# Will this change to a Trainium2 kernel pass its check?

The kernel runs 3 model parts in a row (persimmon, moonl, qwen317) on the 8 cores of one Trainium2 chip. It is written with Tile and Bass and kept as a source tree under src/, which a build step joins into one file. The check builds it, runs it in the instruction-level simulator with the race detector on, and compares the outputs with a reference. The source before the change passes.

## The change

~~~diff
--- a/src/common/job.py
+++ b/src/common/job.py
@@ -11,33 +11,23 @@
         self.P, self.V, self.A, self.G = (Clock(tc, f"{n}_count") for n in ("pe", "dve", "act", "pool"))
         self.mem = Arena(nc)
         self.early, self.late = tc.alloc_semaphore("section_open"), tc.alloc_semaphore("section_result")
-        self.aside = tc.alloc_semaphore("loads_aside")
         self.stream = Stream(self, depth=12)
         self.exchange = Exchange(self)
         self.rank, self.rank_on_act = self.sp.partition_id(), self.act.partition_id()
         self.done, self.results = None, []
     @contextmanager
     def section(self):
-        self.soon, self.results = (self.early, 1), []
-        self.done = {self.soon: [], (self.late, 1): []}
+        self.done, self.results = {(self.early, 1): [], (self.late, 1): []}, []
         with self.tc.tile_critical(done=self.done):
             self.pe.nop().then_inc(self.early, 1)
             yield
             hold(self.pool, *self.results)
             self.pool.nop().then_inc(self.late, 1)
         self.done = None
-    @contextmanager
-    def loads_aside(self):
-        self.soon = (self.aside, 1)
-        self.done = {self.soon: []}
-        with self.tc.tile_critical(done=self.done):
-            self.sp.nop().then_inc(self.aside, 1)
-            yield
-        self.done = None
     def send_rows(self, tile):
         return getattr(self.mem, f"send{tile % 3}")
     def touch(self, *tensors):
-        listed = self.done[self.soon]
+        listed = self.done[self.early, 1]
         for t in tensors:
             if all(t.name != x.name for x in listed):
                 listed.append(t[:])
--- a/src/ending.py
+++ b/src/ending.py
@@ -6,17 +6,8 @@
 def cover(job):
     m = job.mem
     job.key_marks = [None] * 8
-    def part(which, read):
-        prepare.flip_keys(job, range(8 * which, 8 * which + 8), m.ring(2, 3))
-        if which:
-            prepare.clear(job, [read])
-    return part
-def store_y0(job):
-    pages = persimmon_tail.pages(job)
-    job.exchange.to_first(pages)
-    with job.tc.If(job.rank < 1):
-        job.exchange.store(job.outs[0], pages, range(len(pages)))
-def run(job, projected):
+    return lambda which: prepare.flip_keys(job, range(8 * which, 8 * which + 8), m.ring(2, 3))
+def run(job, projected, attended):
     m, x = job.mem, job.exchange
     banks, sum_banks, flip_bank = m.ring(0, 1, 2, 3), m.ring(6, 7), m.banks[4]
     gate_up = mlp.GateUp(job)
@@ -27,23 +18,26 @@
                 copies, _ = mlp.down(job, t, out, banks, gate_up.ready)
                 job.result([out], copies)
             x.scatter(getattr(m, f"recv{t}")[:, :WIDTH], out[:, :WIDTH])
-    store_y0(job)
-    with job.loads_aside():
-        qwen317_plan.load_weights(job, [projected])
+    pages = persimmon_tail.pages(job)
+    x.to_first(pages)
     job.act.preload_act_table_set("silu_and_others")
     with job.section():
         gated = gate_up.blocks(1, range(HIDDEN_BLOCKS))
         job.result([m.tokens1], [gated])
+        qwen317_plan.load_weights(job, [projected])
         prepare.tables(job)
+    with job.tc.If(job.rank < 1):
+        x.store(job.outs[0], pages, range(len(pages)))
     down(4, 3)
     with job.section():
-        gate_up.blocks(0, range(2))
+        gate_up.blocks(0, range(3))
         tail.rows_out(job, 1, sum_banks, only=4)
     x.stack_rows(m.recv5[:, :WIDTH], m.yrows1[16:32, :])
     with job.section():
-        gated = gate_up.blocks(0, range(2, HIDDEN_BLOCKS))
+        gated = gate_up.blocks(0, range(3, HIDDEN_BLOCKS))
         job.result([m.tokens0], [gated])
         qwen317_plan.load_values(job, [gated])
+        prepare.clear(job, [attended])
         job.act.preload_act_table_set("natural_log_exp_and_others")
         normed = enter.pick(job, m.recv5, banks)
     down(0)
--- a/src/moonl/program.py
+++ b/src/moonl/program.py
@@ -1,7 +1,7 @@
 from src.common.attend import finish
 from src.moonl import enter, middle
 from src.moonl.config import WIDTH
-def attention_and_middle(job, order, units, steps, cover):
+def attention_and_middle(job, order, steps, cover):
     m, x = job.mem, job.exchange
     for t in order:
         with job.section():
@@ -13,9 +13,9 @@
         with job.section():
             normed = middle.norm_rows(job, half, m.ring(0, 1))
             if part:
-                cover(0, units.read)
+                cover(0)
             own, _ = enter.flip(job, half, m.middle_normed, normed, "moonl_g_m", m.banks[4:6])
         x.gather(getattr(m, f"tokens{half}")[:], own[:])
     with job.section():
-        cover(1, units.read)
+        cover(1)
 
--- a/src/persimmon/plan.py
+++ b/src/persimmon/plan.py
@@ -54,8 +54,8 @@
     put("flipped1", (128, 16, 48), BF16, 195072, (0, 4))
     put("rows0", (48, 2048), BF16, 196608, (0, 11))
     put("rows1", (48, 2048), BF16, 200704, (0, 11))
-    for t in range(6):
-        put(f"page{t}", (128, 2048), BF16, 49152 + 4096 * t, (9, 9))
+    for t, at in enumerate((39936, 45056, 124160, 173056, 98304, 102400)):
+        put(f"page{t}", (128, 2048), BF16, at, (9, 9))
     put("table16", (128, 560), BF16, 204800, (0, 11))
     put("vec_cols", (128, 128), F32, 205920, (0, 11))
     put("bias_rows", (33, 2048), BF16, 206432, (0, 7))
--- a/src/qwen317/plan.py
+++ b/src/qwen317/plan.py
@@ -13,8 +13,8 @@
     put("wqkv3", (128, 16, 512), BF16, 57344, (10, 11))
     put("wo3", (128, 2, 2048), BF16, 49152, (10, 11))
     put("vcache", (128, 16, 4, 128), BF16, 73728, (10, 11))
-    put("spread_q", (128, 16, 32), BF16, 98304, (9, 11))
-    put("spread_p", (128, 4, 16, 32), BF16, 99328, (9, 11))
+    put("spread_q", (128, 16, 32), BF16, 98304, (10, 11))
+    put("spread_p", (128, 4, 16, 32), BF16, 99328, (10, 11))
     put("gain3", (32, 2, 128), BF16, 206432, (8, 11))
     put("angles3", (32, 2, 64), BF16, 206944, (8, 11))
     put("turn3", (32, 2, 2, 128), F32, 207200, (8, 11))
--- a/src/schedule.py
+++ b/src/schedule.py
@@ -21,6 +21,6 @@
         with job.exchange.block([t[:] for t in buffers], sends=35):
             persimmon_program.attention_and_up(job, own, steps, raised)
             units, steps, projected = handover.down_and_entry(job, TILES)
-            moonl_program.attention_and_middle(job, TILES, units, steps, ending.cover(job))
-            ending.run(job, projected)
+            moonl_program.attention_and_middle(job, TILES, steps, ending.cover(job))
+            ending.run(job, projected, units.read)
 
~~~

## Review

No result is printed yet; the diff moves the page store past a section in src/ending.py, moves prepare.clear and load_weights, and drops the loads_aside block. In the source before the change, which calls stand in run and in what order do pages, to_first, store_y0 and the later sections follow each other?

~~~text
$ cat -n src/ending.py | sed -n '1,75p'
1	from src.moonl import mlp, tail
2	from src.moonl.config import HIDDEN_BLOCKS, WIDTH
3	from src.persimmon import tail as persimmon_tail
4	from src.qwen317 import attend, enter, finish, prepare, project
5	from src.qwen317 import plan as qwen317_plan
6	def cover(job):
7	    m = job.mem
8	    job.key_marks = [None] * 8
9	    def part(which, read):
10	        prepare.flip_keys(job, range(8 * which, 8 * which + 8), m.ring(2, 3))
11	        if which:
12	            prepare.clear(job, [read])
13	    return part
14	def store_y0(job):
15	    pages = persimmon_tail.pages(job)
16	    job.exchange.to_first(pages)
17	    with job.tc.If(job.rank < 1):
18	        job.exchange.store(job.outs[0], pages, range(len(pages)))
19	def run(job, projected):
20	    m, x = job.mem, job.exchange
21	    banks, sum_banks, flip_bank = m.ring(0, 1, 2, 3), m.ring(6, 7), m.banks[4]
22	    gate_up = mlp.GateUp(job)
23	    def down(*tiles):
24	        for t in tiles:
25	            out = job.send_rows(t)
26	            with job.section():
27	                copies, _ = mlp.down(job, t, out, banks, gate_up.ready)
28	                job.result([out], copies)
29	            x.scatter(getattr(m, f"recv{t}")[:, :WIDTH], out[:, :WIDTH])
30	    store_y0(job)
31	    with job.loads_aside():
32	        qwen317_plan.load_weights(job, [projected])
33	    job.act.preload_act_table_set("silu_and_others")
34	    with job.section():
35	        gated = gate_up.blocks(1, range(HIDDEN_BLOCKS))
36	        job.result([m.tokens1], [gated])
37	        prepare.tables(job)
38	    down(4, 3)
39	    with job.section():
40	        gate_up.blocks(0, range(2))
41	        tail.rows_out(job, 1, sum_banks, only=4)
42	    x.stack_rows(m.recv5[:, :WIDTH], m.yrows1[16:32, :])
43	    with job.section():
44	        gated = gate_up.blocks(0, range(2, HIDDEN_BLOCKS))
45	        job.result([m.tokens0], [gated])
46	        qwen317_plan.load_values(job, [gated])
47	        job.act.preload_act_table_set("natural_log_exp_and_others")
48	        normed = enter.pick(job, m.recv5, banks)
49	    down(0)
50	    with job.section():
51	        enter.flip(job, normed, flip_bank)
52	        project.project(job, m.banks[5])
53	    down(1, 2)
54	    with job.section():
55	        tail.rows_out(job, 1, sum_banks)
56	    with job.section():
57	        scored = attend.scores(job, m.banks[6], flip_bank)
58	        softened = attend.soften(job, m.banks[6], scored)
59	        tail.rows_out(job, 0, m.ring(5, 7))
60	    x.to_first(tail.pages(job, range(5)))
61	    with job.section():
62	        mixed = attend.values(job, m.banks[7], flip_bank, softened)
63	        finish.product(job, mixed, banks, m.y3)
64	    x.stack_rows(m.partials3[:], m.y3[:])
65	    with job.tc.If(job.rank < 1):
66	        x.store(job.outs[1], tail.pages(job, range(5)), range(5))
67	    with job.section():
68	        finish.total(job, m.partials3, banks)
69	    with job.tc.If(job.rank < 1):
70	        job.sp.dma_start(job.outs[2][:, :], m.y2[:])
~~~

Pages go through to_first and a guarded store at line 30, before the loads_aside block of lines 31-32; tables stands in the section of lines 34-37. Following the exchange calls of the diff, how does src/common/exchange.py place to_first and store, on which engine and with which semaphores and waits?

~~~text
$ cat -n src/common/exchange.py | sed -n '1,80p'
1	from contextlib import contextmanager
2	from concourse import mybir
3	from concourse.replica_groups import get_cc_xor_peer_info
4	CORES = 8
5	ALL = [list(range(CORES))]
6	class Exchange:
7	    def __init__(self, job):
8	        self.job, self.call, self.used = job, None, 0
9	    @contextmanager
10	    def block(self, buffers, sends):
11	        with self.job.tc.collective(replica_groups=ALL, sems=sends, shared_outs=buffers) as self.call:
12	            self.used = 0
13	            yield
14	    def send(self, dst, src, **pattern):
15	        sem = self.call.sems[self.used]
16	        self.used += 1
17	        count = self.call.remote_dma_broadcast_einops(dst, src, remote_sem=sem, **pattern)
18	        self.call.wait_inc(sem, count, acquire=[dst])
19	    def scatter(self, dst, src):
20	        self.send(dst, src, rearrange="R (S i) n -> S (R i) n")
21	    def gather(self, dst, src):
22	        self.send(dst, src, repeat="R p k i -> S p R k i")
23	    def stack_rows(self, dst, src):
24	        self.send(dst, src, repeat="R p n -> S (R p) n")
25	    def to_first(self, pages):
26	        sem = self.call.sems[self.used]
27	        self.used += 1
28	        for arm in self.job.tc.SwitchCoreId([mybir.EngineType.Pool], n=128):
29	            rank = arm.logical % CORES
30	            first = arm.logical - rank
31	            if rank:
32	                peer = get_cc_xor_peer_info(arm.logical, rank)
33	                to = dict(pid=peer.peer_pid, routing_id=peer.peer_routing_id, dma_engine_mask=peer.peer_dma_mask)
34	                for page, rows in pages:
35	                    self.call.remote_dma(page[16 * rank : 16 * rank + 16, :], rows, remote_sem=sem, **to)
36	            else:
37	                masks = [get_cc_xor_peer_info(first + r, r).peer_dma_mask for r in range(1, CORES)]
38	                count = len(pages) * sum(m.bit_count() for m in masks)
39	                self.call.wait_inc(sem, count, acquire=[page[:] for page, _ in pages])
40	    def store(self, out, pages, tiles):
41	        for t, (page, rows) in zip(tiles, pages):
42	            self.job.sp.dma_start(out[128 * t : 128 * t + 16, :], rows)
43	            self.job.sp.dma_start(out[128 * t + 16 : 128 * t + 128, :], page[16:, :])
~~~

The ending order is known from src/ending.py lines 30-37. The diff narrows the phases of spread_q and spread_p to begin at 10 and puts pages at 98304 and 102400. Which tiles of src/qwen317/plan.py lie at which bytes and phases, and what does load_weights write and after what wait?

~~~text
$ cat -n src/qwen317/plan.py | sed -n '1,70p'
1	import numpy as np
2	from src.common.arena import BF16, F32
3	EIGHT = ("core_a", "core_b", "hbm")
4	SHARDS = {
5	    **{f"qwen317_w_{n}": (None, EIGHT) for n in "qkv"},
6	    **{f"qwen317_{n}_past": (None, EIGHT, None, None) for n in "kv"},
7	    "qwen317_w_o": (EIGHT, None),
8	}
9	VECTORS = ["qwen317_g_a"]
10	def place(mem):
11	    put = mem.place
12	    put("kcache", (128, 16, 512), BF16, 106496, (7, 11))
13	    put("wqkv3", (128, 16, 512), BF16, 57344, (10, 11))
14	    put("wo3", (128, 2, 2048), BF16, 49152, (10, 11))
15	    put("vcache", (128, 16, 4, 128), BF16, 73728, (10, 11))
16	    put("spread_q", (128, 16, 32), BF16, 98304, (9, 11))
17	    put("spread_p", (128, 4, 16, 32), BF16, 99328, (9, 11))
18	    put("gain3", (32, 2, 128), BF16, 206432, (8, 11))
19	    put("angles3", (32, 2, 64), BF16, 206944, (8, 11))
20	    put("turn3", (32, 2, 2, 128), F32, 207200, (8, 11))
21	    put("pick", (32, 2), F32, 209248, (8, 11))
22	    put("x3", (16, 2048), BF16, 173056, (11, 11))
23	    put("partials3", (128, 2048), BF16, 24576, (11, 11))
24	    put("h3", (16, 2048), BF16, 122880, (11, 11))
25	    put("y2", (16, 2048), BF16, 193536 - 4096, (11, 11))
26	    put("y3", (16, 2048), BF16, 126976, (11, 11))
27	    put("h3T", (128, 16, 32), BF16, 131072, (11, 11))
28	    put("qk3", (32, 2, 128), F32, 132096, (11, 11))
29	    put("v3", (32, 128), F32, 133120, (11, 11))
30	    put("turned3", (32, 2, 128), F32, 133632, (11, 11))
31	    put("crossed3", (32, 2, 128), F32, 134656, (11, 11))
32	    put("junk3", (32, 128), F32, 135680, (11, 11))
33	    put("qkr3", (32, 2, 128), BF16, 136192, (11, 11))
34	    put("stats3", (32, 16), F32, 136704, (11, 11))
35	    put("p3", (32, 512), BF16, 136768, (11, 11))
36	    put("mix3", (32, 128), F32, 137792, (11, 11))
37	    put("mixr3", (32, 128), BF16, 138304, (11, 11))
38	    put("mixT3", (128, 32), BF16, 138560, (11, 11))
39	def load_keys(job, parts, after):
40	    m = job.mem
41	    job.touch(m.kcache)
42	    src = job.ins["qwen317_k_past"].rearrange("b o (p j) e -> p (b o) (j e)", j=4)
43	    for i in parts:
44	        job.kcache_marks[i] = job.stream.load(m.kcache[:, 4 * i : 4 * i + 4, :], src[:, 4 * i : 4 * i + 4], after)
45	def load_values(job, after):
46	    m = job.mem
47	    job.touch(m.vcache)
48	    src = job.ins["qwen317_v_past"].rearrange("b o (p j) e -> p (b o) j e", j=4)
49	    job.vcache_marks = [job.stream.load(m.vcache[:, 4 * i : 4 * i + 4], src[:, 4 * i : 4 * i + 4], after) for i in range(4)]
50	def load_weights(job, after):
51	    m, load = job.mem, job.stream.load
52	    job.touch(m.wqkv3, m.wo3)
53	    job.wqkv3_marks = []
54	    for n, at, width in (("q", 0, 256), ("k", 256, 128), ("v", 384, 128)):
55	        w = job.ins[f"qwen317_w_{n}"].rearrange("(k p) c -> p k c", p=128)
56	        job.wqkv3_marks.append(load(m.wqkv3[:, :, at : at + width], w, after))
57	    wo = job.ins["qwen317_w_o"].rearrange("(k p) c -> p k c", p=128)
58	    job.wo3_mark = load(m.wo3[:], wo, after)
59	def load_small(job, after):
60	    m, ins, load = job.mem, job.ins, job.stream.load
61	    job.touch(m.gain3, m.angles3, m.pick)
62	    job.small3_marks = []
63	    for j, n in enumerate(("g_qn", "g_kn")):
64	        g = ins[f"qwen317_{n}"].rearrange("(o c) -> o c", o=1).broadcast_to([32, 128])
65	        job.small3_marks.append(load(m.gain3[:, j, :], g, after))
66	    for j, n in enumerate(("cos", "sin")):
67	        job.small3_marks.append(load(m.angles3[:, j, :], ins[f"qwen317_{n}"].broadcast_to([32, 64]), after))
68	    pick = job.nc.inline_tensor((np.arange(32)[:, None] % 2 == np.arange(2)[None, :]).astype(np.float32), name="pick")
69	    job.small3_marks.append(load(m.pick[:], pick[:, :], after))
~~~

In src/qwen317/plan.py the weights fill 49152 to 73728 and spread_q with spread_p fill 98304 to 103424, so the new pages at 98304 and 102400 share bytes with the spreads. In to_first the call of wait_inc that acquires the pages stands in the Pool switch's arm for rank 0. Which tiles of src/moonl/plan.py, whose package the diff touches, lie on the new page bytes and in which phases?

~~~text
$ cat -n src/moonl/plan.py | sed -n '1,75p'
1	import concourse.bass as bass
2	import numpy as np
3	from src.common import attend
4	from src.common.arena import BF16, F32
5	EIGHT, FOUR = ("core_a", "core_b", "hbm"), ("core_a", "core_b")
6	SHARDS = {
7	    "moonl_w_q": (None, FOUR),
8	    "moonl_w_lift": (None, FOUR),
9	    "moonl_w_o": (FOUR, None),
10	    "moonl_w_gate": (None, EIGHT),
11	    "moonl_w_up": (None, EIGHT),
12	    "moonl_w_down": (EIGHT, None),
13	}
14	VECTORS = [f"moonl_{n}" for n in ("g_a", "g_c", "g_m")]
15	def place(mem):
16	    put = mem.place
17	    put("tokens0", (128, 8, 12, 48), BF16, 24576, (5, 9))
18	    put("tokens1", (128, 8, 12, 32), BF16, 33792, (5, 9))
19	    put("latent0", (128, 8, 4, 48), BF16, 39936, (5, 7))
20	    put("latent1", (128, 8, 4, 32), BF16, 43008, (5, 7))
21	    put("v2", (128, 5, 256), BF16, 45056, (7, 8))
22	    put("krT", (128, 5, 128), BF16, 47616, (7, 8))
23	    put("wq2", (128, 12, 384), BF16, 49152, (1, 7))
24	    put("wkv", (128, 12, 448), BF16, 58368, (1, 7))
25	    put("wlift", (128, 3, 512), BF16, 69120, (1, 7))
26	    put("wgu", (128, 12, 1024), BF16, 73728, (5, 9))
27	    put("wo2", (128, 2, 1536), BF16, 98304, (5, 8))
28	    put("wdn2", (128, 4, 1536), BF16, 139264, (7, 10))
29	    put("qnT", (128, 2, 5, 128), BF16, 151552, (7, 8))
30	    put("knT", (128, 2, 5, 128), BF16, 154112, (7, 8))
31	    put("hid2T", (128, 4, 5, 128), BF16, 151552, (9, 10))
32	    put("res20", (48, 1536), F32, 156672, (8, 11))
33	    put("res21", (32, 1536), F32, 164864, (8, 11))
34	    attend.place(mem, "m_", 173056, (8, 8))
35	    put("own0", (128, 12, 48), BF16, 193536, (5, 10))
36	    put("ownlat0", (128, 4, 48), BF16, 194688, (5, 10))
37	    put("own1", (128, 12, 32), BF16, 195072, (5, 10))
38	    put("ownlat1", (128, 4, 32), BF16, 195840, (5, 10))
39	    put("entry_normed", (48, 1536), BF16, 156672, (6, 7))
40	    put("middle_normed", (48, 1536), BF16, 130048, (8, 9))
41	    put("lat32", (48, 128), F32, 104448, (5, 7))
42	    put("latn", (48, 512), BF16, 104960, (5, 7))
43	    put("room3", (128, 8), F32, 210816, (5, 11))
44	    put("own_angles", (48, 2, 2, 32), BF16, 210848, (1, 7))
45	    put("angles2", (128, 2, 5, 32), BF16, 211104, (1, 7))
46	    put("odd_flag", (128, 1), F32, 211744, (0, 8))
47	    put("qrT", (128, 5, 128), BF16, 122880, (7, 8))
48	    put("wide_angles", (128, 2, 5, 128), BF16, 176896, (5, 7))
49	    put("latp", (128, 3, 5, 128), BF16, 173056, (7, 7))
50	    put("qt", (128, 384), F32, 135424, (7, 7))
51	    put("qx", (128, 384), F32, 136960, (7, 7))
52	    put("qraw", (128, 384), BF16, 138496, (7, 7))
53	    put("yrows0", (48, 1536), BF16, 103424, (10, 11))
54	    put("yrows1", (32, 1536), BF16, 177152, (10, 11))
55	    for t in range(5):
56	        put(f"leaf{t}", (128, 1536), BF16, 90112 + 3072 * (t - 3) if t > 2 else 139264 + 3072 * t, (10, 11) if t > 2 else (11, 11))
57	    for i in range(2):
58	        put(f"turn2_{i}", (128, 5, 128), F32, 124160 + 2560 * i, (7, 7))
59	        put(f"silu{i}", (128, 384), F32, 134144 + 1536 * i, (9, 9))
60	def load_projections(job, after):
61	    m, ins, load = job.mem, job.ins, job.stream.load
62	    job.touch(m.wq2, m.wkv, m.wlift, m.angles2, m.own_angles, m.odd_flag)
63	    odd = job.rank % 2
64	    by_block = lambda name: ins[f"moonl_{name}"].rearrange("(k p) c -> p k c", p=128)
65	    job.wkv_mark = load(m.wkv[:], by_block("w_kv"), after)
66	    job.wq2_marks = []
67	    for h in range(2):
68	        for first, width, at in ((0, 128, 128 * h), (128, 64, 256 + 64 * h)):
69	            src = by_block("w_q")[:, :, bass.ds(odd * 192 + (192 * h + first), width)]
70	            job.wq2_marks.append(load(m.wq2[:, :, at : at + width], src, after))
71	    job.wlift_mark = load(m.wlift[:], by_block("w_lift")[:, :, bass.ds(odd * 256, 512)], after)
72	    job.angle2_marks = []
73	    for j, n in enumerate(("cos", "sin")):
74	        src = ins[f"moonl_{n}"]
75	        job.angle2_marks.append(load(m.angles2[:, j], src.rearrange("(t p) c -> p t c", p=128)))
~~~

The qwen317 placement is known, but what the phase pair in each put means is not. The diff changes src/persimmon/plan.py line 57. Which tiles stand around it, at which bytes and phases?

~~~text
$ cat -n src/persimmon/plan.py | sed -n '12,75p'
12	    put = mem.place
13	    put("first0", (128, 8, 16, 48), BF16, 0, (0, 0))
14	    put("first1", (128, 8, 16, 48), BF16, 12288, (0, 0))
15	    put("gathered0", (128, 8, 16, 48), BF16, 24576, (1, 4))
16	    put("gathered1", (128, 8, 16, 48), BF16, 36864, (1, 4))
17	    put("hT", (128, 16, 768), BF16, 24576, (0, 0))
18	    for i in range(6):
19	        put(f"recv{i}", (128, 2048), BF16, 4096 * i, (1, 11))
20	    put("wqkv", (128, 3, 16, 256), BF16, 49152, (0, 0))
21	    put("wup", (128, 16, 1024), BF16, 73728, (0, 4))
22	    put("wdn", (128, 8, 2048), BF16, 106496, (0, 6))
23	    put("wo", (128, 2, 2048), BF16, 139264, (0, 2))
24	    put("qkT", (128, 4, 768), BF16, 147456, (1, 2))
25	    put("v", (128, 6, 256), BF16, 153600, (0, 2))
26	    put("hidT", (128, 8, 6, 128), BF16, 139264, (3, 6))
27	    for i in range(2):
28	        put(f"qk{i}", (128, 8, 64), F32, 156672 + 2048 * i, (0, 0))
29	        put(f"turned{i}", (128, 8, 64), F32, 160768 + 2048 * i, (0, 0))
30	        put(f"squares{i}", (128, 8, 64), F32, 164864 + 2048 * i, (0, 0))
31	        put(f"crossed{i}", (128, 8, 32), F32, 168960 + 1024 * i, (0, 0))
32	        put(f"qkr{i}", (128, 512), BF16, 171008 + 1024 * i, (0, 0))
33	        put(f"qk_sums{i}", (128, 16), F32, 192256 + 64 * i, (0, 0))
34	    put("turn_a", (128, 6, 2, 64), F32, 186112, (0, 0))
35	    put("turn_b", (128, 6, 2, 32), F32, 189184, (0, 0))
36	    put("angles", (128, 2, 6, 16), BF16, 177792, (0, 0))
37	    put("head_gain", (128, 2, 64), F32, 183744, (0, 0))
38	    put("small_rows", (1, 896), BF16, 184256, (0, 0))
39	    put("norm_cols16", (128, 2, 16), BF16, 179968, (0, 0))
40	    put("norm_cols", (128, 2, 16), F32, 180032, (0, 0))
41	    put("qkv_bias", (128, 768), BF16, 190720, (0, 0))
42	    put("normed0", (48, 2048), BF16, 147456, (0, 0))
43	    put("normed1", (48, 2048), BF16, 173056, (0, 0))
44	    put("table32", (128, 560), F32, 181248, (0, 0))
45	    put("vec_rows", (128, 128), BF16, 183488, (0, 0))
46	    put("res0", (48, 2048), F32, 156672, (1, 5))
47	    put("res1", (48, 2048), F32, 164864, (1, 7))
48	    for i in range(2):
49	        put(f"relu{i}", (128, 384), F32, 151552 + 1536 * i, (3, 4))
50	    attend.place(mem, "p_", 173056, (1, 2))
51	    for i in range(3):
52	        put(f"send{i}", (128, 2048), BF16, 181248 + 4096 * i, (1, 10))
53	    put("flipped0", (128, 16, 48), BF16, 193536, (0, 4))
54	    put("flipped1", (128, 16, 48), BF16, 195072, (0, 4))
55	    put("rows0", (48, 2048), BF16, 196608, (0, 11))
56	    put("rows1", (48, 2048), BF16, 200704, (0, 11))
57	    for t in range(6):
58	        put(f"page{t}", (128, 2048), BF16, 49152 + 4096 * t, (9, 9))
59	    put("table16", (128, 560), BF16, 204800, (0, 11))
60	    put("vec_cols", (128, 128), F32, 205920, (0, 11))
61	    put("bias_rows", (33, 2048), BF16, 206432, (0, 7))
62	    put("ones", (33, 128), BF16, 211776, (0, 7))
63	    put("room", (128, 32), F32, 210528, (0, 11))
64	    put("room2", (128, 32), F32, 210656, (0, 11))
65	    put("eps", (128, 2), F32, 210784, (0, 11))
66	def load_inputs(job):
67	    m, ins, load = job.mem, job.ins, job.stream.load
68	    job.touch(m.wqkv, m.norm_cols16)
69	    cols = ((j, ins[f"persimmon_{n}"].rearrange("(p k) -> p k", k=16)) for j, n in enumerate(("g_a", "b_a")))
70	    job.norm_cols_marks = [load(m.norm_cols16[:, j, :], src) for j, src in cols]
71	    job.wqkv_marks = [[], []]
72	    for part in range(2):
73	        for j, n in enumerate("qkv"):
74	            w = ins[f"persimmon_w_{n}"].rearrange("(p k) c -> p k c", k=16)
75	            ks = slice(8 * part, 8 * part + 8)
~~~

The clearing of the spreads is moved in time by the diff while tables keeps its section, and touch loses its soon entry. Which lines in src/ hold spread_q, spread_p, clear, tables, touch and the flip_keys writer?

~~~text
$ grep -rnE 'spread_|def clear|def tables|clear\(|def touch|\.touch\(|soon|phase|def pages|flip_keys|loads_aside|"page|page\{|units|attended|wait_inc|\.early|def hold' src
src/ending.py:10:        prepare.flip_keys(job, range(8 * which, 8 * which + 8), m.ring(2, 3))
src/ending.py:12:            prepare.clear(job, [read])
src/ending.py:31:    with job.loads_aside():
src/handover.py:36:        job.touch(out)
src/handover.py:60:    units = attention.begin(job, projection.marks)
src/handover.py:61:    steps = units.tiles(order, job.send_rows)
src/handover.py:75:    return units, steps, full
src/qwen317/project.py:8:    job.touch(m.h3T, m.wqkv3, m.qk3, m.v3, m.turned3, m.crossed3, m.junk3, m.qkr3, m.stats3, m.turn3, m.pick, bank.pair)
src/qwen317/plan.py:16:    put("spread_q", (128, 16, 32), BF16, 98304, (9, 11))
src/qwen317/plan.py:17:    put("spread_p", (128, 4, 16, 32), BF16, 99328, (9, 11))
src/qwen317/plan.py:41:    job.touch(m.kcache)
src/qwen317/plan.py:47:    job.touch(m.vcache)
src/qwen317/plan.py:52:    job.touch(m.wqkv3, m.wo3)
src/qwen317/plan.py:61:    job.touch(m.gain3, m.angles3, m.pick)
src/qwen317/enter.py:9:    job.touch(m.x3, m.h3, m.stats3, m.table16)
src/qwen317/enter.py:13:        job.touch(bank.pair)
src/qwen317/enter.py:31:    job.touch(m.h3, m.h3T, m.table16, m.vec_cols, bank.pair)
src/qwen317/finish.py:7:    job.touch(m.mixT3, m.wo3)
src/qwen317/finish.py:14:    job.touch(m.x3)
src/qwen317/prepare.py:5:def flip_keys(job, sequences, banks):
src/qwen317/prepare.py:7:    job.touch(m.kcache, m.table16)
src/qwen317/prepare.py:10:        job.touch(bank.pair)
src/qwen317/prepare.py:24:def tables(job):
src/qwen317/prepare.py:26:    job.touch(m.gain3, m.angles3, m.turn3)
src/qwen317/prepare.py:37:def clear(job, after):
src/qwen317/prepare.py:39:    job.touch(m.spread_q, m.spread_p)
src/qwen317/prepare.py:41:    pool.memset(m.spread_q[:], 0.0)
src/qwen317/prepare.py:42:    job.cleared = job.G.tick(pool.memset(m.spread_p[:], 0.0))
src/qwen317/attend.py:13:    job.touch(m.qkr3, m.spread_q, m.kcache, m.junk3, m.stats3, m.table16, bank.pair, flip_bank.pair)
src/qwen317/attend.py:18:    flip_bank.free = job.V.tick(spread(job, m.spread_q[:], flip_bank.b16[:, :ROWS]))
src/qwen317/attend.py:25:        last = pe.matmul(bank.f32[:ROWS, :], m.spread_q[:, b, :], m.kcache[:, b, :], start=b == 0, stop=b == SEQUENCES - 1)
src/qwen317/attend.py:30:    job.touch(m.p3, m.stats3)
src/qwen317/attend.py:45:    job.touch(m.p3, m.spread_p, m.vcache, m.mix3, m.mixr3, m.mixT3, m.v3, m.stats3, m.table16, bank.pair, flip_bank.pair)
src/qwen317/attend.py:54:        flip_bank.free = V.tick(spread(job, m.spread_p[:, j], flip_bank.b16[:, ROWS * j : ROWS * j + ROWS]))
src/qwen317/attend.py:60:            last = pe.matmul(out, m.spread_p[:, j, b, :], m.vcache[:, b, j, :], start=at == 0, stop=at == 63)
src/moonl/tail.py:10:    job.touch(res)
src/moonl/tail.py:13:def pages(job, tiles):
src/moonl/mlp.py:15:        job.touch(m.wgu, m.hid2T, tokens)
src/moonl/mlp.py:20:                job.touch(bank.pair, slot.t)
src/moonl/mlp.py:38:    job.touch(m.hid2T, m.wdn2)
(142 lines in all)
~~~

The grep listed touch lines and put clear's memsets on pool at src/qwen317/prepare.py 41-42, but no phase calls, because its list stopped at 40 of 142. The placements show page4 and page5 over wo2, lat32, latn, the spreads and yrows0. How does Arena treat overlapping tiles and their phases?

~~~text
$ grep -rnE . src/common/arena.py
1:from concourse import mybir
2:from src.common.order import Ring
3:F32, BF16 = mybir.dt.float32, mybir.dt.bfloat16
4:SIZE = {F32: 4, BF16: 2}
5:BASE = 16512
6:BYTES = 212736
7:class Bank:
8:    def __init__(self, pair, half):
9:        self.pair = pair
10:        self.f32 = pair[:, 512 * half : 512 * half + 512]
11:        self.b16 = self.f32.bitcast(BF16)
12:        self.free = None
13:class Arena:
14:    def __init__(self, nc):
15:        self.nc, self.placed, self.mem = nc, [], {}
16:        self.slab = nc.alloc_sbuf_tensor("slab", [128, BYTES], mybir.dt.uint8)
17:        self.pairs = [nc.alloc_psum_tensor(f"pair{i}", [128, 1024], F32) for i in range(4)]
18:        self.banks = [Bank(self.pairs[i // 2], i % 2) for i in range(8)]
19:    def place(self, name, shape, dtype, at, phases):
20:        size = SIZE[dtype]
21:        for n in shape[1:]:
22:            size *= n
23:        assert at % 32 == 0 and at + size <= BYTES, (name, at, size)
24:        for other, lo, hi, first, last in self.placed:
25:            apart = at >= hi or lo >= at + size or phases[0] > last or first > phases[1]
26:            assert apart, f"{name} at {at}+{size} meets {other} at {lo}..{hi}"
27:        self.placed.append((name, at, at + size, *phases))
28:        self.mem[name] = self.nc.alloc_sbuf_tensor_at(name, list(shape), dtype, offset=BASE + at)
29:        return self.mem[name]
30:    def __getattr__(self, name):
31:        return self.__dict__["mem"][name]
32:    def numbered(self, name, numbers):
33:        return [self.mem[f"{name}{i}"] for i in numbers]
34:    def ring(self, *numbers):
35:        return Ring(self.banks[i] for i in numbers)
~~~

Arena.place asserts byte overlap only against the stated phases and the names are separate allocations in one slab, so it orders no instruction. The diff keeps exchange.block with buffers in src/schedule.py. Which tiles are in buffers, and what encloses attention, ending.run and the pages?

~~~text
$ cat -n src/schedule.py | sed -n '1,30p'
1	from src import ending, handover
2	from src.moonl import plan as moonl_plan
3	from src.moonl import program as moonl_program
4	from src.persimmon import plan as persimmon_plan
5	from src.persimmon import program as persimmon_program
6	from src.qwen317 import plan as qwen317_plan
7	VECTORS = persimmon_plan.VECTORS + moonl_plan.VECTORS + qwen317_plan.VECTORS
8	TILES = (0, 1, 3, 4, 2)
9	def run(job):
10	    persimmon_plan.place(job.mem)
11	    moonl_plan.place(job.mem)
12	    qwen317_plan.place(job.mem)
13	    m = job.mem
14	    buffers = [m.gathered0, m.gathered1, m.tokens0, m.tokens1, m.latent0, m.latent1, m.partials3]
15	    buffers += m.numbered("recv", range(6)) + m.numbered("page", range(6)) + m.numbered("leaf", range(5))
16	    def raised(mark):
17	        moonl_plan.load_gate_up(job, [mark])
18	        moonl_plan.load_attention(job, [mark])
19	    with job.tc.manual_schedule():
20	        own, steps = persimmon_program.opening(job, VECTORS, lambda mark: moonl_plan.load_projections(job, [mark]))
21	        with job.exchange.block([t[:] for t in buffers], sends=35):
22	            persimmon_program.attention_and_up(job, own, steps, raised)
23	            units, steps, projected = handover.down_and_entry(job, TILES)
24	            moonl_program.attention_and_middle(job, TILES, units, steps, ending.cover(job))
25	            ending.run(job, projected)
~~~

Buffers in src/schedule.py lines 14-15 include the pages, tokens, recv and leaf tiles, and line 19 opens manual_schedule around line 21's collective. The diff moves block 2 of gate_up.blocks(0, ...) into the earlier section. In src/moonl/mlp.py, of which the grep printed three lines, which banks, silu slots and waits does blocks use, and what does GateUp hold between two calls?

~~~text
$ cat -n src/moonl/mlp.py | sed -n '1,60p'
1	from concourse import mybir
2	from src.common.order import Ring, Slot, hold
3	from src.common.products import partial_sums
4	from src.moonl.config import BLOCKS, HALVES, HIDDEN_BLOCKS, WIDTH
5	Op, Act = mybir.AluOpType, mybir.ActivationFunctionType
6	class GateUp:
7	    def __init__(self, job):
8	        m = job.mem
9	        self.job, self.banks = job, m.ring(0, 1, 2, 3)
10	        self.silus = Ring([Slot(m.silu0), Slot(m.silu1)])
11	    def blocks(self, half, which):
12	        job, m, pe, act, dve = self.job, self.job.mem, self.job.pe, self.job.act, self.job.dve
13	        tokens, tiles = getattr(m, f"tokens{half}"), HALVES[half]
14	        width = 128 * len(tiles)
15	        job.touch(m.wgu, m.hid2T, tokens)
16	        hold(pe, *job.wgu_marks)
17	        for h in which:
18	            slot, fulls, banks = self.silus.next(), [], [self.banks.next() for _ in range(2)]
19	            for j, bank in enumerate(banks):
20	                job.touch(bank.pair, slot.t)
21	                hold(pe, bank.free)
22	                for k in range(BLOCKS):
23	                    w = m.wgu[:, k, 512 * j + 128 * h : 512 * j + 128 * h + 128]
24	                    last = pe.matmul(bank.f32[:, :width], w, tokens[:, :, k, :], start=k == 0, stop=k == BLOCKS - 1)
25	                fulls.append(job.P.tick(last))
26	            hold(act, fulls[0], slot.free)
27	            banks[0].free = job.A.tick(act.activation(slot.t[:, :width], banks[0].f32[:, :width], Act.Silu))
28	            hold(dve, fulls[1], banks[0].free)
29	            order = dict(r=8, t=len(tiles))
30	            out = m.hid2T[:, h, tiles[0] : tiles[-1] + 1, :].rearrange("p t (r i) -> p r t i", r=8)
31	            gate = slot.t[:, :width].rearrange("p (r t i) -> p r t i", **order)
32	            up = banks[1].f32[:, :width].rearrange("p (r t i) -> p r t i", **order)
33	            banks[1].free = slot.free = job.V.tick(dve.tensor_tensor(out, gate, up, Op.mult))
34	        self.ready = slot.free
35	        return fulls[1]
36	def down(job, tile, out, banks, wait):
37	    m = job.mem
38	    job.touch(m.hid2T, m.wdn2)
39	    rows = lambda k: m.hid2T[:, k, tile, :]
40	    weights = lambda k, cut: m.wdn2[:, k, cut]
41	    return partial_sums(job, banks, rows, HIDDEN_BLOCKS, weights, range(WIDTH // 512), out, (wait, *job.wdn2_marks))
~~~

Blocks holds bank.free and slot.free per block, and fulls[1] of the final block closes the PE reads, so three blocks keep their guards. What stays open is whether the memsets of clear, touched in a critical section, wait for the store's DMA on page4 and page5. Which pages of docs/ tell how tile_critical, done, acquire and If order such accesses?

~~~text
$ grep -rnE 'tile_critical|done=|shared_outs|acquire|tc\.If|manual_schedule|overlap' docs
(library or docs, not printed)
~~~

The grep over docs pointed to docs/trainium-docs/programming-models/02-tile.md at line 87 on other cores' writes and at lines 118 to 154 on done and aliases. How do those lines say that a touched tensor waits for aliases at a section's entry?

~~~text
$ cat -n docs/trainium-docs/programming-models/02-tile.md | sed -n '116,182p'
(library or docs, not printed)
~~~

Lines 153-154 of docs/trainium-docs/programming-models/02-tile.md say that with done= Tile holds an instruction of the body until earlier uses of its tensors are over, and that tensors which alloc_sbuf_tensor_at placed on shared bytes under different names are ordered, in code that stands in no body and where a body begins or ends, as if they were one tensor, so clear's memsets wait for the store of page4 and page5. Which src/ lines wait on clear's mark and place scatter and gather of the attention that ends the old users of the page bytes?

~~~text
$ grep -rnE 'cleared|units|\.read\b|scatter\(|gather\(|finish\(|job\.result\(|norm_rows\(' src
src/ending.py:28:                job.result([out], copies)
src/ending.py:29:            x.scatter(getattr(m, f"recv{t}")[:, :WIDTH], out[:, :WIDTH])
src/ending.py:36:        job.result([m.tokens1], [gated])
src/ending.py:45:        job.result([m.tokens0], [gated])
src/handover.py:23:            job.result([out], copies)
src/handover.py:24:        x.scatter(getattr(m, f"recv{t}")[:], out[:])
src/handover.py:27:    x.gather(m.tokens0[:], own[:])
src/handover.py:37:    x.gather(m.latent0[:], lat[:])
src/handover.py:41:        job.result([out], [*first, *rest])
src/handover.py:44:    x.gather(m.tokens1[:], own[:])
src/handover.py:45:    x.scatter(m.recv5[:], out[:])
src/handover.py:50:        job.result([m.tokens0], [asked])
src/handover.py:53:    x.gather(m.latent1[:], lat[:])
src/handover.py:60:    units = attention.begin(job, projection.marks)
src/handover.py:61:    steps = units.tiles(order, job.send_rows)
src/handover.py:70:        job.result([m.tokens1], [asked])
src/handover.py:75:    return units, steps, full
src/qwen317/enter.py:27:    job.result([stacked], [read])
src/qwen317/finish.py:11:    job.result([m.y3], copies)
src/qwen317/finish.py:16:    job.result([m.y2, received], [*marks, read])
src/qwen317/prepare.py:42:    job.cleared = job.G.tick(pool.memset(m.spread_p[:], 0.0))
src/qwen317/attend.py:17:    hold(dve, flipped, job.cleared)
src/qwen317/attend.py:52:    hold(dve, flipped, job.cleared)
src/moonl/tail.py:12:    job.result([out, *received], [*marks, read])
src/moonl/project.py:85:        job.result([latent], [self.moved])
src/moonl/enter.py:23:    job.result([out], marks)
src/moonl/enter.py:61:    job.result([out], [flip_bank.free])
src/moonl/middle.py:5:def norm_rows(job, half, banks):
src/moonl/middle.py:12:    job.result(received, [read])
src/moonl/program.py:4:def attention_and_middle(job, order, units, steps, cover):
src/moonl/program.py:8:            _, rows, copies = finish(steps)
src/moonl/program.py:9:            job.result([rows], copies)
src/moonl/program.py:10:        x.scatter(getattr(m, f"recv{t}")[:, :WIDTH], rows[:, :WIDTH])
src/moonl/program.py:14:            normed = middle.norm_rows(job, half, m.ring(0, 1))
src/moonl/program.py:16:                cover(0, units.read)
src/moonl/program.py:18:        x.gather(getattr(m, f"tokens{half}")[:], own[:])
src/moonl/program.py:20:        cover(1, units.read)
src/schedule.py:23:            units, steps, projected = handover.down_and_entry(job, TILES)
src/schedule.py:24:            moonl_program.attention_and_middle(job, TILES, units, steps, ending.cover(job))
src/common/exchange.py:19:    def scatter(self, dst, src):
(74 lines in all)
~~~

The grep showed that src/qwen317/attend.py lines 17 and 52 hold dve on job.cleared and that program.py lines 8-18 scatter finished rows before the token gathers. It did not print the last reader of wq2, wkv and wlift behind projected, nor the engine of a gather's wait; both stay open. Does the changed kernel pass its check?

## Verdict

1. The pages leave 49152 to 73728, the store follows the section of gate_up block half 1, load_weights enters that section, clear moves from the last section of src/moonl/program.py to the section with load_values, and a third block of half 0 joins the section with rows_out for tile 4.
2. Before, wqkv3 and wo3 shared bytes with the pages, so their loads waited for the store. Now they share bytes with wq2, wkv and wlift, guarded by the projected mark; its last reader was not read, so this is open, likely sound.
3. page4 and page5 share 98304 to 103424 with the spreads. Clear stands after the store; by 02-tile.md lines 153-154 its memsets wait for the store's earlier reads of these pages, which alloc_sbuf_tensor_at placed on shared bytes under other names. The attended mark is kept, and attend.py lines 17 and 52 hold job.cleared.
4. x3, h3, y3 and yrows0 share page bytes, and ending.py writes or lists them after the store; the alias rule applies likewise. Arena's assertion holds for the placements read.
5. Remote page writes on core 0 meet old bytes of wo2, v2, krT and attention scratch. program.py lines 8-18 finish and scatter rows before token gathers; a peer likely passes those waits before to_first. The waiting engine was not read.
6. In mlp.py each block holds bank.free and slot.free, and the final block's mark covers the earlier matmuls in PE order, so three blocks are safe.
7. The heaviest risk is step 3, which is closed by the alias waits; no cycle appeared.

Forecast: passes.

## The check

~~~text
tile_stack_persimmon_moonl_qwen317.py: 43 modules, 1839 lines
Relative error of output 0 in the simulator: 3.856e-03
Relative error of output 1 in the simulator: 5.331e-03
Relative error of output 2 in the simulator: 5.075e-03
1 passed
~~~

## What the pass rests on

The check passed with output errors of 3.856e-03, 5.331e-03 and 5.075e-03, which answers that the change passes but not on which order it rests. The spreads share bytes 98304 to 103424 with page4 and page5, and clear stands after the guarded store in src/ending.py. Does the check fail when clear stands ahead of that store?

The order of the store of the pages before prepare.clear guards page4 and page5, whose bytes spread_q and spread_p reuse. The alias waits of Tile follow the traced order, so with clear in the section ahead of the store the memsets come after the arrivals and before the store's reads. On core 0 the store in src/common/exchange.py line 43 should then read bytes last written through spread_q, which the check should report as conflicting memory, a bad read.

~~~diff
--- a/src/ending.py
+++ b/src/ending.py
@@ -26,6 +26,7 @@
         job.result([m.tokens1], [gated])
         qwen317_plan.load_weights(job, [projected])
         prepare.tables(job)
+        prepare.clear(job, [attended])
     with job.tc.If(job.rank < 1):
         x.store(job.outs[0], pages, range(len(pages)))
     down(4, 3)
@@ -37,7 +38,6 @@
         gated = gate_up.blocks(0, range(3, HIDDEN_BLOCKS))
         job.result([m.tokens0], [gated])
         qwen317_plan.load_values(job, [gated])
-        prepare.clear(job, [attended])
         job.act.preload_act_table_set("natural_log_exp_and_others")
         normed = enter.pick(job, m.recv5, banks)
     down(0)
~~~

~~~text
tile_stack_persimmon_moonl_qwen317.py: 43 modules, 1839 lines
E   concourse.bass_interp.WorkerRaceCondition: Worker process crashed during simulation: 1 (exit code 1)
E   Worker 1 raised bass_rust.RaceCondition: Single-core race (core 0)
E   READ(timed_kernel/page4_162) without proper synchronization with prior op WRITE(timed_kernel/spread_q_228) which is Pool instruction #70, but this READ is only synchronized with Pool instructions through #53. The current op is SDMA packets on HWDGE queue of SP (qSPDynamicHW) engines 0,1,2,3,4,5,6,7,8,9,10,11,12,13,14,15 (#71 on engine 0).
E   Prior Instruction I-5447 :  PL Memset wait:S[collective_16_88]>=16 out=[dt.bfloat16@timed_kernel/spread_q_228_set:[[512, 128], [1, 512]]] mode=Const constant=0  layer=timed_kernel
E   Current Instruction I-5463 :  SP DMACopy wait:S[DMAHW1_88]>=16 out=[dt.bfloat16@out_0_set+1081344:[[2048, 112], [1, 2048]]] in=[dt.bfloat16@timed_kernel/page4_162_set+32768:[[2048, 112], [1, 2048]]] queue=qSPDynamicHW mode=Copy oob_is_err=True cce_op=AluOpType.bypass single_packet=False ant_dge_precooked=True  update:S[DMAHW1_88]+=16 layer=timed_kernel
E   Prior WRITE AP: PhysicalAccessPattern(ap=[[512, 128], [1, 512]], offset=0, dtype=dt.bfloat16, dynamic_ap_info=None, memref='timed_kernel/spread_q_228', memsetref='timed_kernel/spread_q_228_set', shape_register=None, bass_ap=None)
E   Current READ AP: PhysicalAccessPattern(ap=[[2048, 112], [1, 2048]], offset=32768, dtype=dt.bfloat16, dynamic_ap_info=None, memref='timed_kernel/page4_162', memsetref='timed_kernel/page4_162_set', shape_register=None, bass_ap=None)
E   Shadow view of prior WRITE:1608
E   Shadow view of current READ:1899
E   Prior Instruction Traceback:
E     File "test_sim_stack_persimmon_moonl_qwen317.py", line 1161, in test_tile_stack_persimmon_moonl_qwen317
E       _rtest()
E     File "test_sim_stack_persimmon_moonl_qwen317.py", line 867, in test_tile_stack_persimmon_moonl_qwen317
E       _ret = tile_stack_persimmon_moonl_qwen317_kernel(tc, ins, outs)
E     File "src/main.py:9, in tile_stack_persimmon_moonl_qwen317_kernel
E       schedule__run(common_job__Job(tc, ins, outs))
E     File "src/schedule.py:25, in schedule__run
E       ending__run(job, projected, units.read)
E     File "src/ending.py:29, in ending__run
E       qwen317_prepare__clear(job, [attended])
E     File "src/qwen317/prepare.py:41, in qwen317_prepare__clear
E       pool.memset(m.spread_q[:], 0.0)
E   Current Instruction Traceback:
E     File "test_sim_stack_persimmon_moonl_qwen317.py", line 1161, in test_tile_stack_persimmon_moonl_qwen317
E       _rtest()
E     File "test_sim_stack_persimmon_moonl_qwen317.py", line 867, in test_tile_stack_persimmon_moonl_qwen317
E       _ret = tile_stack_persimmon_moonl_qwen317_kernel(tc, ins, outs)
E     File "src/main.py:9, in tile_stack_persimmon_moonl_qwen317_kernel
E       schedule__run(common_job__Job(tc, ins, outs))
E     File "src/schedule.py:25, in schedule__run
E       ending__run(job, projected, units.read)
E     File "src/ending.py:31, in ending__run
E       x.store(job.outs[0], pages, range(len(pages)))
E     File "src/common/exchange.py:43, in store
E       self.job.sp.dma_start(out[128 * t + 16 : 128 * t + 128, :], page[16:, :])
E   caused by RuntimeError: in instruction I-5463: OpDebugInfo(OpDebugInfoData { op_name: None, tensorizer_id: None, filename: Some("tile_stack_persimmon_moonl_qwen317.py"), lineno: Some(107), bass_funcname: Some("common_exchange__Exchange.store"), kernel_name: Some("test_tile_stack_persimmon_moonl_qwen317:timed_kernel"), 
1 failed
~~~

## Why

In the changed kernel page4 and page5 share bytes with spread_q and spread_p, and prepare.clear stands behind the store of the pages. With clear in the section ahead of that store, core 0 raised RaceCondition: the read of page4 at src/common/exchange.py line 43 was synchronized with Pool only through #53, and the memset of spread_q is #70. That run bears out the order, but not which wait holds the memsets behind the store's reads.

The try slipped in taking alias waits to put the store's reads behind the memset. In fact touch lists spread_q under section_open, which pe.nop increments at the section's start, so that value does not show the memset finished.

On shared bytes clear ahead of the store raced and clear behind it passed; before the change clear stood ahead, on separate bytes.

Read before the verdict: src/ending.py:1-75, src/common/exchange.py:1-80, src/qwen317/plan.py:1-70, src/moonl/plan.py:1-75, src/persimmon/plan.py:12-75, src/schedule.py:1-30, src/moonl/mlp.py:1-60, docs/trainium-docs/programming-models/02-tile.md:116-182.
